# Will this change to a Trainium2 kernel pass its check?

The kernel runs 3 model parts in a row (gte, moonl, ernie) on the 8 cores of one Trainium2 chip. It is written with Tile and Bass and kept as a source tree under src/, which a build step joins into one file. The check builds it, runs it in the instruction-level simulator with the race detector on, and compares the outputs with a reference. The source before the change passes.

## The change

~~~diff
--- a/src/common/exchange.py
+++ b/src/common/exchange.py
@@ -8,4 +8,7 @@
     send(cc, sem, out, mine, "repeat", "R p f -> S p R f")
 def scatter(cc, sem, out, mine):
     send(cc, sem, out, mine, "rearrange", "R p S f -> S p R f")
+def credit(cc, sem):
+    told = cc.remote_sem_update_broadcast(cc.sems[sem])
+    cc.wait_inc(cc.sems[sem], told.ins.remote_sem_inc(), block_collective=True)
 
--- a/src/ernie/load.py
+++ b/src/ernie/load.py
@@ -44,7 +44,8 @@
             else:
                 nc.vector.wait_ge(s.pe[0], i + 1)
                 nc.vector.tensor_copy(p.kt[:, u, :], both[:, 0:1408]).then_inc(s.dve[0], 1)
-        done[(s.pe[0], n)] = whole(*(p.k[u] for u in seqs), c.ident, *a.pair[2:4])
+        done[(s.pe[0], n)] = whole(*(p.k[u] for u in seqs), c.ident, *a.pair[2 : 2 + min(2, n)])
         done[(s.dve[0], (n + 1) // 2)] = whole(p.kt, a.pair[2])
-        done[(s.act[0], n // 2)] = whole(p.kt, a.pair[3])
+        if n > 1:
+            done[(s.act[0], n // 2)] = whole(p.kt, a.pair[3])
 
--- a/src/ernie/mix.py
+++ b/src/ernie/mix.py
@@ -18,6 +18,7 @@
     parts, stat, done = p.z_all[:].rearrange("p (b g) (k i) -> p g b k i", g=2, k=8), a.bank(2)[:, 0:24], {}
     with tc.tile_critical(name="ernie_norm", done=done):
         clock.keep(nc, c, a.bank(3), 4)
+        nc.sync.wait_ge(s.dve[0], 1)
         nc.vector.tensor_tensor(p.z[:].rearrange("p k (b i) -> p b k i", b=4), parts[:, 0], parts[:, 1], OP.add).then_inc(s.dve[0], 1)
         nc.scalar.wait_ge(s.dve[0], 1)
         nc.scalar.activation(p.sq[:], p.z[:], ACT.Square).then_inc(s.act[0], 1)
--- a/src/gte/attend.py
+++ b/src/gte/attend.py
@@ -4,8 +4,9 @@
 from src.gte.config import SCALE, TILE_COL, TILE_ROWS
 from src.gte.project import GROUPS, angles, chunk
 OP, ACT, AX = mybir.AluOpType, mybir.ActivationFunctionType, mybir.AxisListType
-LATE_BANK = (6, 7, 6, 7, 6, 7)
-ORDER = "S0 S1 L0 S2 L1 T0 S3 L2 T1 S4 L3 T2 S5 L4 T3 L5 S6 M0 M1 M2 T4 S7 M3 T5 S8 M4 T6 M5 T7 M6 T8 M7 M8"
+LATE_BANK = (6, 7, 6, 4, 7, 6)
+LATE_COUNT = (1, 2, 4, 3, 5, 6)
+ORDER = "L0 L1 S0 S1 L3 S2 T0 S3 L2 T1 S4 L4 T2 S5 L5 T3 S6 M0 M1 M2 T4 S7 M3 T5 S8 M4 T6 M5 T7 M6 T8 M7 M8"
 PARTS = ((0, 3, 6, slice(0, 320)), (1, 6, 7, slice(0, 320)), (2, 8, 6, slice(0, 256)), (2, 9, 7, slice(256, 320)))
 def tile_scores(nc, p, a, s, n):
     h, i = n // 3, n % 3
@@ -20,8 +21,8 @@
     last.then_inc(s.pe[0], 1)
 def late_projection(nc, c, p, a, s, n):
     bank = a.bank(LATE_BANK[n])
-    if n >= 2:
-        nc.tensor.wait_ge((s.dve[3], s.dve[3], s.dve[3], s.act[2])[n - 2], (2, 4, 6, 1)[n - 2])
+    if n in (2, 4, 5):
+        nc.tensor.wait_ge(s.dve[3], {2: 2, 4: 4, 5: 6}[n])
     if n < 3:
         chunk(nc, p, bank[:, 0:320], GROUPS[n][1], GROUPS[n][2], 1).then_inc(s.pe[3], 1)
         return
@@ -39,6 +40,8 @@
     rows, out, one = TILE_ROWS[i], turned_tile(a, n), dict(stop=True, skip_group_check=True)
     q = slice(TILE_COL[i], TILE_COL[i] + rows)
     nc.tensor.wait_ge(s.dve[1], n + 1)
+    if n == 0:
+        nc.tensor.wait_ge(s.act[2], 1)
     if n < 7:
         nc.tensor.wait_ge(s.act[0], n)
     for j in range(5):
@@ -74,7 +77,7 @@
     _, what, cols = GROUPS[g]
     (b, cs), third = angles(p, what), a.bank(LATE_BANK[g])[:, 0:320]
     t = p.t[2 * (g % 2) : 2 * (g % 2) + 2]
-    nc.vector.wait_ge(s.pe[3], g + 1)
+    nc.vector.wait_ge(s.pe[3], LATE_COUNT[g])
     if g == 2:
         nc.vector.wait_ge(s.pool[0], 1)
     stt(t[0][0:64, :], third[0:64], b[0:64, 1:2], cs[0:64, 0, cols], OP.add, OP.mult).then_inc(s.dve[3], 1)
@@ -103,13 +106,14 @@
     for k in range(1, 4):
         scaled(nc, p, a, s, k)
 def weights(nc, p, a, s):
+    values(nc, p, a, s, 0)
     for n in range(9):
         h, i = n // 3, n % 3
         nc.scalar.wait_ge(s.pe[1], n + 1)
         out = p.pt[h][:, :, TILE_COL[i] : TILE_COL[i] + TILE_ROWS[i]]
         nc.scalar.activation(out, turned_tile(a, n), ACT.Exp, scale=SCALE).then_inc(s.act[0], 1)
-        if n in (1, 2, 3):
-            values(nc, p, a, s, n - 1)
+        if n in (1, 2):
+            values(nc, p, a, s, n)
         for k in ((0,) if n == 4 else (1,) if n == 6 else (2, 3) if n == 8 else ()):
             h, tiles, bank, cols = PARTS[k]
             nc.scalar.wait_ge(s.pe[2], tiles)
@@ -119,7 +123,7 @@
 def values(nc, p, a, s, n):
     j = 2 * n
     tiles = min(2, 5 - j)
-    nc.scalar.wait_ge(s.pe[3], n + 4)
+    nc.scalar.wait_ge(s.pe[3], LATE_COUNT[n + 3])
     src = a.bank(LATE_BANK[n + 3])[:, 0 : 256 * tiles].rearrange("p (j n) -> p j n", j=tiles)[:, :, 0:192].rearrange("p j (h e) -> p j h e", h=3)
     nc.scalar.copy(p.va[:, j : j + tiles, :, 0:64], src).then_inc(s.act[2], 1)
 def scaled(nc, p, a, s, k):
@@ -138,7 +142,7 @@
         done[(s.pe[0], 9)] = whole(*p.qz, *p.kt, *a.pair[0:2])
         done[(s.pe[1], 9)] = whole(*p.qz, *p.kt, c.ones, *p.diag, *a.pair[0:3])
         done[(s.pe[2], 9)] = whole(p.va, *p.pt, a.pair[3])
-        done[(s.pe[3], 6)] = whole(p.wk, p.wq, p.wv, p.xt, p.xq, p.bv, a.pair[3])
+        done[(s.pe[3], 6)] = whole(p.wk, p.wq, p.wv, p.xt, p.xq, p.bv, *a.pair[2:4])
         done[(s.dve[0], 9)] = whole(p.negm, *a.pair[0:2])
         done[(s.dve[1], 9)] = whole(c.ident, p.negm, *p.diag)
         done[(s.dve[2], 2)] = whole(p.mix_send[0])
@@ -147,5 +151,5 @@
         done[(s.pool[0], 2)] = whole(p.kt[1], *p.t)
         done[(s.act[0], 9)] = whole(*p.pt, *a.pair[0:3])
         done[(s.act[1], 8)] = whole(*p.rec, a.pair[3])
-        done[(s.act[2], 3)] = whole(p.va, a.pair[3])
+        done[(s.act[2], 3)] = whole(p.va, *a.pair[2:4])
 
--- a/src/gte/project.py
+++ b/src/gte/project.py
@@ -1,6 +1,7 @@
 from concourse import mybir
 from src.common import stream
 from src.common.order import whole
+from src.gte.rows import half
 OP = mybir.AluOpType
 GROUPS = ((0, "k", slice(0, 320)), (2, "k", slice(320, 640)), (4, "q", slice(0, 320)))
 def chunk(nc, p, out, what, cols, m):
@@ -10,8 +11,21 @@
     return last
 def angles(p, what):
     return (p.bcol[:, 3:6], p.cst) if what == "k" else (p.bcol[:, 0:3], p.csq)
+def turn_angles(nc, c, p, a, s, pid):
+    for i in range(2):
+        bank = a.bank_bf(5 + i)[:, 0:640]
+        for t in range(5):
+            last = nc.tensor.transpose(bank[:, 128 * t : 128 * t + 128], p.cs4[:, i, t, :], c.ident[:])
+        last.then_inc(s.pe[2], 1)
+        out = p.cst[:, i : i + 1, :].rearrange("p o (s i) -> p o s i", i=80)
+        nc.scalar.wait_ge(s.pe[2], 1 + i)
+        nc.scalar.copy(out[:, 0, :, 64:80], bank[:, 0:128].rearrange("p (s i) -> p s i", i=16)).then_inc(s.act[0], 1)
+        nc.scalar.copy(out[:, 0, :, 0:64], bank[:, 128:640].rearrange("p (s i) -> p s i", i=64)).then_inc(s.act[0], 1)
+    nc.vector.wait_ge(s.act[0], 4)
+    nc.vector.tensor_copy(p.csq[:].rearrange("p k (s i) -> p k s i", i=40), half(p.cst[:], pid)).then_inc(s.dve[2], 1)
 def turns(nc, p, a, s):
     stt = nc.vector.scalar_tensor_tensor
+    nc.vector.wait_ge(s.dve[2], 2)
     for g, (first, what, cols) in enumerate(GROUPS):
         b, cs = angles(p, what)
         t = p.t[2 * (g % 2) : 2 * (g % 2) + 2]
@@ -34,8 +48,7 @@
     last.then_inc(s.pe[1], 1)
     nc.vector.wait_ge(s.pe[1], 1)
     nc.vector.tensor_copy(p.bcol[:], a.bank(7)[:, 0:6]).then_inc(s.dve[2], 1)
-    nc.vector.wait_ge(s.dve[2], 1)
-def run(tc, nc, c, p, a, s, loads):
+def run(tc, nc, c, p, a, s, pid, loads):
     done = {}
     with tc.tile_critical(name="gte_project", done=done):
         stream.issue(nc, s.load, loads)
@@ -43,15 +56,20 @@
         nc.gpsimd.memset(p.va[:, :, :, 64:128], 1.0).then_inc(s.pool[1], 1)
         for first, what, cols in GROUPS:
             for i, m in enumerate((0, 2)):
+                if first + i == 5:
+                    nc.tensor.wait_ge(s.act[0], 2)
                 chunk(nc, p, a.bank(first + i)[:, 0:320], what, cols, m).then_inc(s.pe[0], 1)
                 if first == i == 0:
                     biases(nc, c, p, a, s)
+                    turn_angles(nc, c, p, a, s, pid)
         turns(nc, p, a, s)
         done[(s.pe[0], 6)] = whole(p.wk, p.wq, p.xt, p.xq, *a.pair[0:3])
         done[(s.dve[0], 4)] = whole(*a.pair[0:2])
-        done[(s.dve[0], 6)] = whole(p.bcol, p.cst, p.csq, a.pair[2])
+        done[(s.dve[0], 6)] = whole(p.cst, p.csq, a.pair[2])
         done[(s.pe[1], 1)] = whole(p.brow, c.ones, a.pair[3])
-        done[(s.dve[2], 1)] = whole(p.bcol, a.pair[3])
+        done[(s.pe[2], 2)] = whole(p.cs4, c.ident, *a.pair[2:4])
+        done[(s.act[0], 4)] = whole(p.cst, *a.pair[2:4])
+        done[(s.dve[2], 2)] = whole(p.bcol, p.csq, a.pair[3])
         done[(s.dve[1], 1)] = whole(p.qz[0])
         done[(s.dve[1], 2)] = whole(p.qz[1], *p.t)
         done[(s.pool[0], 2)] = whole(p.kt[0], *p.t)
--- a/src/gte/rows.py
+++ b/src/gte/rows.py
@@ -12,6 +12,8 @@
 def own_order(t, ap):
     blocks = ap.rearrange("p k (s i) -> p k s i", i=80)
     return blocks[:, :, :, 64:80] if t == 0 else blocks[:, :, 2 * t - 2 : 2 * t, 0:64]
+def half(ap, pid):
+    return ap.rearrange("p k (s i) -> p k s i", i=80)[:, :, :, bass.ds(40 * (pid % 2), 40)]
 def split(t, ap):
     return ap.rearrange("p k (s i) -> p k s i", i=16 if t == 0 else 64)
 def swap_halves(engine, w):
@@ -37,16 +39,6 @@
         else:
             nc.vector.wait_ge(turned, t + 1)
             nc.vector.tensor_copy(out, src).then_inc(s.dve[0], 1)
-    nc.tensor.wait_ge(ready, 5)
-    for i in range(2):
-        bank = a.bank_bf(5 + i)[:, 0:640]
-        for t in range(5):
-            last = nc.tensor.transpose(bank[:, 128 * t : 128 * t + 128], p.cs4[:, i, t, :], c.ident[:])
-        last.then_inc(turned, 1)
-        out = p.cst[:, i : i + 1, :].rearrange("p o (s i) -> p o s i", i=80)
-        nc.scalar.wait_ge(turned, 6 + i)
-        nc.scalar.copy(out[:, 0, :, 64:80], bank[:, 0:128].rearrange("p (s i) -> p s i", i=16)).then_inc(s.act[0], 1)
-        nc.scalar.copy(out[:, 0, :, 0:64], bank[:, 128:640].rearrange("p (s i) -> p s i", i=64)).then_inc(s.act[0], 1)
 def spread_angles(nc, p, s):
     cos, sin = (p.cs4[:, i].rearrange("p t (h two e) -> p t h two e", two=2, e=32) for i in range(2))
     flat = p.cs4[:, 0].rearrange("p t (q e) -> p t q e", e=32)
@@ -71,11 +63,9 @@
     for half, t in ((slice(64, 128), p.qz[0]), (slice(0, 64), p.qz[1]), (slice(64, 128), p.qz[2]), (slice(64, 128), p.kt[1]), (slice(0, 128), p.negm)):
         nc.vector.memset(t[half, :], 0.0).then_inc(s.dve[2], 1)
 def pick(nc, p, s, pid):
-    nc.vector.wait_ge(s.act[0], 6)
+    nc.vector.wait_ge(s.act[0], 2)
     nc.vector.wait_ge(s.dve[0], 3)
-    half = lambda ap: ap.rearrange("p k (s i) -> p k s i", i=80)[:, :, :, bass.ds(40 * (pid % 2), 40)]
-    nc.vector.tensor_copy(p.xq[:].rearrange("p k (s i) -> p k s i", i=40), half(p.xt[:])).then_inc(s.dve[1], 1)
-    nc.vector.tensor_copy(p.csq[:].rearrange("p k (s i) -> p k s i", i=40), half(p.cst[:])).then_inc(s.dve[1], 1)
+    nc.vector.tensor_copy(p.xq[:].rearrange("p k (s i) -> p k s i", i=40), half(p.xt[:], pid)).then_inc(s.dve[1], 1)
 def run(tc, nc, c, p, a, s, ins, pid):
     todo, done = loads(p, ins), {}
     with tc.tile_critical(name="gte_rows", done=done):
@@ -95,12 +85,11 @@
         done[(s.angle[0], 16)] = done[(s.angle[1], 16)] = whole(p.cs)
         done[(s.pool[0], 5)] = whole(c.ones, c.ident, p.cs, p.cs4)
         done[(s.pool[1], 4)] = whole(p.wq)
-        done[(s.pe[0], 7)] = whole(p.rows, c.ident, p.cs4, c.ones, *a.pair)
+        done[(s.pe[0], 5)] = whole(p.rows, c.ident, c.ones, *a.pair)
         done[(s.act[0], 2)] = whole(p.xt, a.pair[1], a.pair[0])
-        done[(s.act[0], 6)] = whole(p.cst, *a.pair[2:4])
         done[(s.dve[0], 3)] = whole(p.xt, *a.pair[0:3])
         done[(s.dve[1], 4)] = whole(p.wk)
         done[(s.dve[1], 8)] = whole(p.brow)
-        done[(s.dve[1], 10)] = whole(p.xq, p.csq)
+        done[(s.dve[1], 9)] = whole(p.xq)
         done[(s.dve[2], 5)] = whole(*p.qz, p.kt[1], p.negm)
 
--- a/src/moonl/attend.py
+++ b/src/moonl/attend.py
@@ -66,10 +66,9 @@
         nc.scalar.activation(out, a.bank(3 + n % 3)[:, 0 : 128 * i + 128], ACT.Exp, scale=SCALE).then_inc(s.act[0], 1)
         if n in (4, 5):
             nc.scalar.wait_ge(s.pe[2], n - 1)
-            inverse(nc, s, p.rec[n - 4][:, 0, :], a.bank(n + 2)[64:128, 256:512], 2 * n - 7)
+            inverse(nc, s, p.rec[0][:, n - 4, :], a.bank(n + 2)[64:128, 256:512], 2 * n - 7)
     nc.scalar.wait_ge(s.pe[2], 8)
-    for h in range(2):
-        inverse(nc, s, p.rec[h][:, 1, :], a.bank(2)[64:128, 256 * h : 256 * h + 256], 2 * h + 5)
+    inverse(nc, s, p.rec[1][:].rearrange("p h q -> p (h q)"), a.bank(2)[64:128], 5)
 def inverse(nc, s, out, total, first):
     nc.scalar.activation(out, total, ACT.Ln).then_inc(s.act[1], 1)
     nc.scalar.wait_ge(s.act[1], first)
@@ -77,10 +76,10 @@
 def scaled(nc, p, a, s):
     for k in range(4):
         h, late = k % 2, k < 2
-        nc.vector.wait_ge(s.act[1], 2 * k + 2)
+        nc.vector.wait_ge(s.act[1], min(2 * k + 2, 6))
         out = p.mix_send[64 * h : 64 * h + 64].rearrange("p s i -> p (s i)")[:, 256 if late else 0 : 512 if late else 256]
         src = a.bank(6 + h)[0:64, 256:512] if late else a.bank(2)[0:64, 256 * h : 256 * h + 256]
-        nc.vector.tensor_tensor(out, src, p.rec[h][:, k // 2, :], OP.mult).then_inc(s.dve[2], 1)
+        nc.vector.tensor_tensor(out, src, p.rec[k // 2][:, h, :], OP.mult).then_inc(s.dve[2], 1)
 def run(tc, nc, c, p, a, s, loads):
     done = {}
     with tc.tile_critical(name="moonl_attend", done=done):
@@ -97,5 +96,5 @@
         done[(s.dve[1], 8)] = whole(c.ident, p.negm, *p.diag)
         done[(s.dve[2], 4)] = whole(p.mix_send, *p.rec, a.pair[1], a.pair[3])
         done[(s.act[0], 8)] = whole(*p.pt, *a.pair[1:3])
-        done[(s.act[1], 8)] = whole(*p.rec, a.pair[1], a.pair[3])
+        done[(s.act[1], 6)] = whole(*p.rec, a.pair[1], a.pair[3])
 
--- a/src/moonl/project.py
+++ b/src/moonl/project.py
@@ -4,7 +4,6 @@
 OP = mybir.AluOpType
 def matmuls(nc, c, p, a, s):
     h, lk = ([t[:].rearrange("p r (k i) -> p r k i", k=3) for t in ts] for ts in (p.h_all, [p.lk_all]))
-    clock.keep(nc, c, a.bank(0), 4)
     for piece in range(2):
         for m in (1, 0):
             for k in range(3 * piece, 3 * piece + 3):
@@ -19,6 +18,7 @@
         for k in range(2):
             last = nc.tensor.matmul(out, lk[0][:, r, k, :], p.lift4[:, k, 128:256], start=r < 2 and k == 0, stop=k == 1, skip_group_check=True)
     last.then_inc(s.pe[0], 1)
+    clock.keep(nc, c, a.bank(7), 8)
 def plain_parts(nc, p, a, s):
     for n, bank, out in ((2, 0, p.qt), (3, 2, p.kt)):
         nc.scalar.wait_ge(s.pe[0], n)
@@ -56,7 +56,8 @@
         matmuls(nc, c, p, a, s)
         plain_parts(nc, p, a, s)
         turned_parts(nc, p, a, s)
-        done[(s.pe[0], 4)] = whole(c.ones, p.wq4, *p.h_all, p.lift4, p.lk_all, *a.pair[0:2])
+        done[(s.pe[0], 4)] = whole(p.wq4, *p.h_all, p.lift4, p.lk_all, *a.pair[0:2])
+        done[(s.pe[0], 4)] += whole(c.ones, a.pair[3])
         done[(s.act[0], 5)] = whole(*p.qt, *p.kt, p.va, *a.pair[0:2])
         done[(s.dve[0], 6)] = whole(*p.qt, *p.kt, *p.t, p.cos, p.sin, p.lk_all, *a.pair[0:2])
 
--- a/src/schedule.py
+++ b/src/schedule.py
@@ -28,14 +28,14 @@
     c, g, m, e = consts.place(a), gte_plan.place(a), moonl_plan.place(a), ernie_plan.place(a)
     y0_dram, y1_dram = nc.dram_tensor("y0_gathered", [8, 80, 768], BF), nc.dram_tensor("y1_gathered", [8, 64, 1024], BF)
     landing = [t[:] for t in (*g.mix, *g.x1_all, *g.y_all, y0_dram, *m.h_all, m.lk_all, m.mix, *m.h2_all, *m.y_all, y1_dram, e.x_all, e.z_all, e.y_all)]
-    with tc.manual_schedule(), exchange.opened(tc, landing, 22) as cc:
+    with tc.manual_schedule(), exchange.opened(tc, landing, 24) as cc:
         program(tc, nc, ins, outs, cc, a, s, c, g, m, e, y0_dram, y1_dram)
 def program(tc, nc, ins, outs, cc, a, s, c, g, m, e, y0_dram, y1_dram):
     pid = nc.vector.partition_id()
     nc.scalar.preload_act_table_set("natural_log_exp_and_others")
     gte_rows.run(tc, nc, c, g, a, s, ins, pid)
     consts.masks(tc, nc, c, s)
-    gte_project.run(tc, nc, c, g, a, s, gte_mix.loads(g, ins) + gte_ffn.loads(g, ins))
+    gte_project.run(tc, nc, c, g, a, s, pid, gte_mix.loads(g, ins) + gte_ffn.loads(g, ins))
     moonl_ffn_loads = moonl_load.ffn_loads(m, ins)
     gte_attend.run(tc, nc, c, g, a, s, moonl_load.loads(m, ins) + ernie_load.angle_loads(e, ins) + consts.loads(c, ins) + moonl_ffn_loads[0:2])
     for i in range(2):
@@ -59,29 +59,32 @@
     exchange.gather(cc, 9, m.lk_all[:], m.lk[:].rearrange("p k i -> p (k i)"))
     gte_finish.rows(tc, nc, c, g, a, s)
     moonl_project.pads(tc, nc, m, s)
-    ernie_load.turn_keys(tc, nc, c, e, a, s, (0, 1))
-    moonl_project.run(tc, nc, c, m, a, s, values[0:2] + ernie_load.weight_loads(e, ins, "qkv"))
+    ernie_load.turn_keys(tc, nc, c, e, a, s, (0,))
+    moonl_project.run(tc, nc, c, m, a, s, values[0:1] + ernie_load.weight_loads(e, ins, "qkv"))
+    exchange.credit(cc, 22)
     exchange.send(cc, 10, y0_dram[:], g.y0_rows[:], "repeat", "R p f -> S R p f")
     moonl_attend.run(tc, nc, c, m, a, s, [])
     exchange.scatter(cc, 11, m.mix[:], m.mix_send[:])
-    ernie_load.turn_keys(tc, nc, c, e, a, s, (2, 3))
-    moonl_mix.run(tc, nc, c, m, a, s, g.y0, values[2:4] + ernie_load.weight_loads(e, ins, ("gate",)))
+    ernie_load.turn_keys(tc, nc, c, e, a, s, (1, 2))
+    moonl_mix.run(tc, nc, c, m, a, s, g.y0, values[1:3] + ernie_load.weight_loads(e, ins, ("gate",)))
     for q in range(2):
         exchange.scatter(cc, 12 + q, m.h2_all[q][:], m.h2_send[q][:])
-    ernie_load.turn_keys(tc, nc, c, e, a, s, (4, 5))
-    moonl_ffn.run(tc, nc, m, a, s, ernie_load.weight_loads(e, ins, "o") + values[4:6])
+    ernie_load.turn_keys(tc, nc, c, e, a, s, (3,))
+    moonl_ffn.run(tc, nc, m, a, s, ernie_load.weight_loads(e, ins, "o") + values[3:4])
     for q in range(4):
         exchange.scatter(cc, 14 + q, m.y_all[q][:], m.y_send[q][:])
     gte_finish.store(nc, y0_dram, outs[0])
+    ernie_load.turn_keys(tc, nc, c, e, a, s, (4, 5))
     moonl_finish.run(tc, nc, c, m, a, s, e.x_send)
     exchange.scatter(cc, 18, e.x_all[:], e.x_send[:])
     moonl_finish.rows(tc, nc, c, m, a, s)
-    ernie_enter.run(tc, nc, c, e, a, s, ernie_load.weight_loads(e, ins, ("up", "down")))
+    ernie_enter.run(tc, nc, c, e, a, s, values[4:6] + ernie_load.weight_loads(e, ins, ("up", "down")))
+    exchange.credit(cc, 23)
+    exchange.send(cc, 19, y1_dram[:], m.y1_rows[:], "repeat", "R p f -> S R p f")
     ernie_attend.run(tc, nc, c, e, a, s)
     ernie_mix.part(tc, nc, c, e, a, s)
     exchange.gather(cc, 20, e.z_all[:], e.z_part[:])
     ernie_mix.normed(tc, nc, c, e, a, s)
-    exchange.send(cc, 19, y1_dram[:], m.y1_rows[:], "repeat", "R p f -> S R p f")
     nc.sync.dma_start(out=outs[1][:].rearrange("(r p) f -> r p f", r=8), in_=y1_dram[:])
     ernie_ffn.run(tc, nc, e, a, s)
     exchange.gather(cc, 21, e.y_all[:], e.y_part[:])
~~~

## Review

The diff reorders the late projections in src/gte/attend.py: LATE_BANK, LATE_COUNT, ORDER and several wait counts all change there. Starting from that hunk, this read asks which engine writes each late bank, which semaphore each wait uses, and which bank the score tiles and turned tiles occupy in the source before the change.

~~~text
$ cat -n src/gte/attend.py | sed -n '1,80p'
1	from concourse import mybir
2	from src.common import stream
3	from src.common.order import whole
4	from src.gte.config import SCALE, TILE_COL, TILE_ROWS
5	from src.gte.project import GROUPS, angles, chunk
6	OP, ACT, AX = mybir.AluOpType, mybir.ActivationFunctionType, mybir.AxisListType
7	LATE_BANK = (6, 7, 6, 7, 6, 7)
8	ORDER = "S0 S1 L0 S2 L1 T0 S3 L2 T1 S4 L3 T2 S5 L4 T3 L5 S6 M0 M1 M2 T4 S7 M3 T5 S8 M4 T6 M5 T7 M6 T8 M7 M8"
9	PARTS = ((0, 3, 6, slice(0, 320)), (1, 6, 7, slice(0, 320)), (2, 8, 6, slice(0, 256)), (2, 9, 7, slice(256, 320)))
10	def tile_scores(nc, p, a, s, n):
11	    h, i = n // 3, n % 3
12	    rows, col, out = TILE_ROWS[i], TILE_COL[i], a.pair[n % 2]
13	    if n >= 2:
14	        nc.tensor.wait_ge(s.dve[0], n - 1)
15	    if n == 6:
16	        nc.tensor.wait_ge(s.dve[3], 7)
17	        nc.tensor.wait_ge(s.pool[0], 2)
18	    for lo, hi in ((0, 512), (512, 640)):
19	        last = nc.tensor.matmul(out[0:rows, lo:hi], p.qz[h][:, col : col + rows], p.kt[h // 2][:, lo:hi], start=True, stop=True)
20	    last.then_inc(s.pe[0], 1)
21	def late_projection(nc, c, p, a, s, n):
22	    bank = a.bank(LATE_BANK[n])
23	    if n >= 2:
24	        nc.tensor.wait_ge((s.dve[3], s.dve[3], s.dve[3], s.act[2])[n - 2], (2, 4, 6, 1)[n - 2])
25	    if n < 3:
26	        chunk(nc, p, bank[:, 0:320], GROUPS[n][1], GROUPS[n][2], 1).then_inc(s.pe[3], 1)
27	        return
28	    for j in range(2 * (n - 3), min(5, 2 * (n - 3) + 2)):
29	        out = bank[:, 256 * (j % 2) : 256 * (j % 2) + 192]
30	        for k in range(6):
31	            nc.tensor.matmul(out, p.xt[:, k, 128 * j : 128 * j + 128], p.wv[:, k, :], start=k == j % 2 == 0, stop=False, skip_group_check=True)
32	        last = nc.tensor.matmul(out, c.ones[0:1, :], p.bv[:], start=False, stop=True, skip_group_check=True)
33	    last.then_inc(s.pe[3], 1)
34	def turned_tile(a, n):
35	    rows = TILE_ROWS[n % 3]
36	    return a.pair[(2, 1, 0)[max(0, n - 6)]][:, 0 : 5 * rows].rearrange("p (j q) -> p j q", j=5)
37	def turned_scores(nc, c, p, a, s, n):
38	    h, i = n // 3, n % 3
39	    rows, out, one = TILE_ROWS[i], turned_tile(a, n), dict(stop=True, skip_group_check=True)
40	    q = slice(TILE_COL[i], TILE_COL[i] + rows)
41	    nc.tensor.wait_ge(s.dve[1], n + 1)
42	    if n < 7:
43	        nc.tensor.wait_ge(s.act[0], n)
44	    for j in range(5):
45	        nc.tensor.matmul(out[:, j], p.kt[h // 2][:, 128 * j : 128 * j + 128], p.qz[h][:, q], start=j * rows in (0, 512), **one)
46	    for blocks in ((slice(0, 4), slice(4, 5)) if rows == 128 else (slice(0, 5),)):
47	        shift = p.diag[h][:, q].unsqueeze(1).broadcast_to([128, blocks.stop - blocks.start, rows])
48	        last = nc.tensor.matmul(out[:, blocks], c.ones[:], shift, start=False, **one)
49	    last.then_inc(s.pe[1], 1)
50	def mix(nc, p, a, s, n):
51	    h, i = n // 3, n % 3
52	    q = slice(TILE_COL[i], TILE_COL[i] + TILE_ROWS[i])
53	    if n == 0:
54	        nc.tensor.wait_ge(s.act[2], 3)
55	    if n in (6, 8):
56	        nc.tensor.wait_ge(s.dve[2], n // 2 - 2)
57	    nc.tensor.wait_ge(s.act[0], n + 1)
58	    for j in range(5):
59	        last = nc.tensor.matmul(a.bank(7 if n == 8 else 6 + h % 2)[:, q], p.va[:, j, h, :], p.pt[h][:, j, q], start=j == 0, stop=True, skip_group_check=True)
60	    last.then_inc(s.pe[2], 1)
61	def matmuls(nc, c, p, a, s):
62	    for step in ORDER.split():
63	        n = int(step[1])
64	        if step[0] == "S":
65	            tile_scores(nc, p, a, s, n)
66	        elif step[0] == "L":
67	            late_projection(nc, c, p, a, s, n)
68	        elif step[0] == "T":
69	            turned_scores(nc, c, p, a, s, n)
70	        else:
71	            mix(nc, p, a, s, n)
72	def late_turn(nc, p, a, s, g):
73	    stt = nc.vector.scalar_tensor_tensor
74	    _, what, cols = GROUPS[g]
75	    (b, cs), third = angles(p, what), a.bank(LATE_BANK[g])[:, 0:320]
76	    t = p.t[2 * (g % 2) : 2 * (g % 2) + 2]
77	    nc.vector.wait_ge(s.pe[3], g + 1)
78	    if g == 2:
79	        nc.vector.wait_ge(s.pool[0], 1)
80	    stt(t[0][0:64, :], third[0:64], b[0:64, 1:2], cs[0:64, 0, cols], OP.add, OP.mult).then_inc(s.dve[3], 1)
~~~

Lines 21 to 49 show that T0 writes a.pair[2]; with the diff's LATE_BANK, L3 now writes bank 4. Hazards so far: L3 against T0 in bank 4, L2, L4 and L5 overwriting banks 6 and 7, and mix, with M0 in bank 6 and M3 in bank 7. This read asks in which order DVE, Pool and Activation issue their halves of those waits.

~~~text
$ cat -n src/gte/attend.py | sed -n '72,151p'
72	def late_turn(nc, p, a, s, g):
73	    stt = nc.vector.scalar_tensor_tensor
74	    _, what, cols = GROUPS[g]
75	    (b, cs), third = angles(p, what), a.bank(LATE_BANK[g])[:, 0:320]
76	    t = p.t[2 * (g % 2) : 2 * (g % 2) + 2]
77	    nc.vector.wait_ge(s.pe[3], g + 1)
78	    if g == 2:
79	        nc.vector.wait_ge(s.pool[0], 1)
80	    stt(t[0][0:64, :], third[0:64], b[0:64, 1:2], cs[0:64, 0, cols], OP.add, OP.mult).then_inc(s.dve[3], 1)
81	    stt(t[1][0:64, :], third[64:128], b[64:128, 1:2], cs[64:128, 1, cols], OP.add, OP.mult).then_inc(s.dve[3], 1)
82	    if what == "k":
83	        nc.gpsimd.wait_ge(s.dve[3], 2 * g + 2)
84	        nc.gpsimd.tensor_tensor(p.kt[1][0:64, cols], t[0][0:64, :], t[1][0:64, :], OP.add).then_inc(s.pool[0], 1)
85	    else:
86	        nc.vector.wait_ge(s.dve[3], 6)
87	        nc.vector.tensor_tensor(p.qz[2][0:64, :], t[0][0:64, :], t[1][0:64, :], OP.add).then_inc(s.dve[3], 1)
88	def maxima(nc, c, p, a, s):
89	    for n in range(10):
90	        if n < 9:
91	            rows = TILE_ROWS[n % 3]
92	            nc.vector.wait_ge(s.pe[0], n + 1)
93	            nc.vector.tensor_reduce(p.negm[0:rows, n : n + 1], a.pair[n % 2][0:rows, 0:640], AX.X, OP.max, negate=True).then_inc(s.dve[0], 1)
94	        if n >= 1:
95	            h, i = (n - 1) // 3, (n - 1) % 3
96	            nc.vector.wait_ge(s.dve[0], n)
97	            out = p.diag[h][:, TILE_COL[i] : TILE_COL[i] + TILE_ROWS[i]]
98	            nc.vector.tensor_scalar(out, c.ident[:, 0 : TILE_ROWS[i]], p.negm[:, n - 1 : n], None, OP.mult).then_inc(s.dve[1], 1)
99	        if 1 <= n <= 3:
100	            late_turn(nc, p, a, s, n - 1)
101	        if n == 8:
102	            scaled(nc, p, a, s, 0)
103	    for k in range(1, 4):
104	        scaled(nc, p, a, s, k)
105	def weights(nc, p, a, s):
106	    for n in range(9):
107	        h, i = n // 3, n % 3
108	        nc.scalar.wait_ge(s.pe[1], n + 1)
109	        out = p.pt[h][:, :, TILE_COL[i] : TILE_COL[i] + TILE_ROWS[i]]
110	        nc.scalar.activation(out, turned_tile(a, n), ACT.Exp, scale=SCALE).then_inc(s.act[0], 1)
111	        if n in (1, 2, 3):
112	            values(nc, p, a, s, n - 1)
113	        for k in ((0,) if n == 4 else (1,) if n == 6 else (2, 3) if n == 8 else ()):
114	            h, tiles, bank, cols = PARTS[k]
115	            nc.scalar.wait_ge(s.pe[2], tiles)
116	            nc.scalar.activation(p.rec[h][:, cols], a.bank(bank)[64:128, cols], ACT.Ln).then_inc(s.act[1], 1)
117	            nc.scalar.wait_ge(s.act[1], 2 * k + 1)
118	            nc.scalar.activation(p.rec[h][:, cols], p.rec[h][:, cols], ACT.Exp, scale=-1.0).then_inc(s.act[1], 1)
119	def values(nc, p, a, s, n):
120	    j = 2 * n
121	    tiles = min(2, 5 - j)
122	    nc.scalar.wait_ge(s.pe[3], n + 4)
123	    src = a.bank(LATE_BANK[n + 3])[:, 0 : 256 * tiles].rearrange("p (j n) -> p j n", j=tiles)[:, :, 0:192].rearrange("p j (h e) -> p j h e", h=3)
124	    nc.scalar.copy(p.va[:, j : j + tiles, :, 0:64], src).then_inc(s.act[2], 1)
125	def scaled(nc, p, a, s, k):
126	    h, _, bank, cols = PARTS[k]
127	    nc.vector.wait_ge(s.act[1], 2 * k + 2)
128	    out = p.mix_send[h // 2][64 * (h % 2) : 64 * (h % 2) + 64].rearrange("p s i -> p (s i)")
129	    nc.vector.tensor_tensor(out[:, cols], a.bank(bank)[0:64, cols], p.rec[h][:, cols], OP.mult).then_inc(s.dve[2], 1)
130	def run(tc, nc, c, p, a, s, loads):
131	    done = {}
132	    with tc.tile_critical(name="gte_attend", done=done):
133	        stream.issue(nc, s.load, loads)
134	        stream.list_done(done, s.load, loads)
135	        matmuls(nc, c, p, a, s)
136	        maxima(nc, c, p, a, s)
137	        weights(nc, p, a, s)
138	        done[(s.pe[0], 9)] = whole(*p.qz, *p.kt, *a.pair[0:2])
139	        done[(s.pe[1], 9)] = whole(*p.qz, *p.kt, c.ones, *p.diag, *a.pair[0:3])
140	        done[(s.pe[2], 9)] = whole(p.va, *p.pt, a.pair[3])
141	        done[(s.pe[3], 6)] = whole(p.wk, p.wq, p.wv, p.xt, p.xq, p.bv, a.pair[3])
142	        done[(s.dve[0], 9)] = whole(p.negm, *a.pair[0:2])
143	        done[(s.dve[1], 9)] = whole(c.ident, p.negm, *p.diag)
144	        done[(s.dve[2], 2)] = whole(p.mix_send[0])
145	        done[(s.dve[2], 4)] = whole(p.mix_send[1], *p.rec, a.pair[3])
146	        done[(s.dve[3], 7)] = whole(p.bcol, p.cst, p.csq, *p.t, p.qz[2], a.pair[3])
147	        done[(s.pool[0], 2)] = whole(p.kt[1], *p.t)
148	        done[(s.act[0], 9)] = whole(*p.pt, *a.pair[0:3])
149	        done[(s.act[1], 8)] = whole(*p.rec, a.pair[3])
150	        done[(s.act[2], 3)] = whole(p.va, a.pair[3])
~~~

Lines 88 to 124 answer the order question: DVE runs late_turn 0, 1, 2 after S1, S2, S3; with the new ORDER the LATE_COUNT values 1, 2, 4 and 3, 5, 6 match the PE sequence, so banks 6, 7 and 4 keep reader waits. Next hazard, from the project.py hunk: which banks and semaphores do biases, turns and the moved turn_angles share?

~~~text
$ cat -n src/gte/project.py | sed -n '1,60p'
1	from concourse import mybir
2	from src.common import stream
3	from src.common.order import whole
4	OP = mybir.AluOpType
5	GROUPS = ((0, "k", slice(0, 320)), (2, "k", slice(320, 640)), (4, "q", slice(0, 320)))
6	def chunk(nc, p, out, what, cols, m):
7	    w, x = (p.wk, p.xt) if what == "k" else (p.wq, p.xq)
8	    for k in range(6):
9	        last = nc.tensor.matmul(out, w[:, k, 128 * m : 128 * m + 128], x[:, k, cols], start=k == 0, stop=k == 5)
10	    return last
11	def angles(p, what):
12	    return (p.bcol[:, 3:6], p.cst) if what == "k" else (p.bcol[:, 0:3], p.csq)
13	def turns(nc, p, a, s):
14	    stt = nc.vector.scalar_tensor_tensor
15	    for g, (first, what, cols) in enumerate(GROUPS):
16	        b, cs = angles(p, what)
17	        t = p.t[2 * (g % 2) : 2 * (g % 2) + 2]
18	        if g == 2:
19	            nc.vector.wait_ge(s.pool[0], 1)
20	        for i, col in enumerate((0, 2)):
21	            nc.vector.wait_ge(s.pe[0], 2 * g + i + 1)
22	            stt(t[i][:], a.bank(first + i)[:, 0:320], b[:, col : col + 1], cs[:, i, cols], OP.add, OP.mult).then_inc(s.dve[0], 1)
23	        if what == "k":
24	            nc.gpsimd.wait_ge(s.dve[0], 2 * g + 2)
25	            nc.gpsimd.tensor_tensor(p.kt[0][:, cols], t[0][:], t[1][:], OP.add).then_inc(s.pool[0], 1)
26	    nc.vector.wait_ge(s.dve[0], 6)
27	    for h in range(2):
28	        half = slice(64 * h, 64 * h + 64)
29	        nc.vector.tensor_tensor(p.qz[h][half, :], p.t[0][half, :], p.t[1][half, :], OP.add).then_inc(s.dve[1], 1)
30	def biases(nc, c, p, a, s):
31	    for m in range(6):
32	        row = p.brow[:, m // 3, 128 * (m % 3) : 128 * (m % 3) + 128]
33	        last = nc.tensor.matmul(a.bank(7)[:, m : m + 1], row, c.ones[0:1, 0:1], start=m == 0, stop=True, skip_group_check=True)
34	    last.then_inc(s.pe[1], 1)
35	    nc.vector.wait_ge(s.pe[1], 1)
36	    nc.vector.tensor_copy(p.bcol[:], a.bank(7)[:, 0:6]).then_inc(s.dve[2], 1)
37	    nc.vector.wait_ge(s.dve[2], 1)
38	def run(tc, nc, c, p, a, s, loads):
39	    done = {}
40	    with tc.tile_critical(name="gte_project", done=done):
41	        stream.issue(nc, s.load, loads)
42	        stream.list_done(done, s.load, loads)
43	        nc.gpsimd.memset(p.va[:, :, :, 64:128], 1.0).then_inc(s.pool[1], 1)
44	        for first, what, cols in GROUPS:
45	            for i, m in enumerate((0, 2)):
46	                chunk(nc, p, a.bank(first + i)[:, 0:320], what, cols, m).then_inc(s.pe[0], 1)
47	                if first == i == 0:
48	                    biases(nc, c, p, a, s)
49	        turns(nc, p, a, s)
50	        done[(s.pe[0], 6)] = whole(p.wk, p.wq, p.xt, p.xq, *a.pair[0:3])
51	        done[(s.dve[0], 4)] = whole(*a.pair[0:2])
52	        done[(s.dve[0], 6)] = whole(p.bcol, p.cst, p.csq, a.pair[2])
53	        done[(s.pe[1], 1)] = whole(p.brow, c.ones, a.pair[3])
54	        done[(s.dve[2], 1)] = whole(p.bcol, a.pair[3])
55	        done[(s.dve[1], 1)] = whole(p.qz[0])
56	        done[(s.dve[1], 2)] = whole(p.qz[1], *p.t)
57	        done[(s.pool[0], 2)] = whole(p.kt[0], *p.t)
58	        done[(s.pool[1], 1)] = whole(p.va)
~~~

Lines 13 to 58 show DVE waiting on pe[0] for banks 0 to 5 and on pe[1] for bank 7. The diff adds transposes in banks 5 and 6 and Activation copies out of them, with waits on pe[2], act[0] and dve[2] that match their counts. Hazard opened by the move: cs4 now lives into gte_project, where csq is now written, and whose loads stream in. This grep asks where cs4, cst, csq and the moonl rec tiles are placed.

~~~text
$ grep -rnE 'cs4|csq|cst\b|xq\b|"rec|rec =|z_part|pe\[2\], 2|y0_rows|y1_rows|kt = |def place' src
src/gte/project.py:7:    w, x = (p.wk, p.xt) if what == "k" else (p.wq, p.xq)
src/gte/project.py:12:    return (p.bcol[:, 3:6], p.cst) if what == "k" else (p.bcol[:, 0:3], p.csq)
src/gte/project.py:50:        done[(s.pe[0], 6)] = whole(p.wk, p.wq, p.xt, p.xq, *a.pair[0:3])
src/gte/project.py:52:        done[(s.dve[0], 6)] = whole(p.bcol, p.cst, p.csq, a.pair[2])
src/gte/rows.py:44:            last = nc.tensor.transpose(bank[:, 128 * t : 128 * t + 128], p.cs4[:, i, t, :], c.ident[:])
src/gte/rows.py:46:        out = p.cst[:, i : i + 1, :].rearrange("p o (s i) -> p o s i", i=80)
src/gte/rows.py:51:    cos, sin = (p.cs4[:, i].rearrange("p t (h two e) -> p t h two e", two=2, e=32) for i in range(2))
src/gte/rows.py:52:    flat = p.cs4[:, 0].rearrange("p t (q e) -> p t q e", e=32)
src/gte/rows.py:77:    nc.vector.tensor_copy(p.xq[:].rearrange("p k (s i) -> p k s i", i=40), half(p.xt[:])).then_inc(s.dve[1], 1)
src/gte/rows.py:78:    nc.vector.tensor_copy(p.csq[:].rearrange("p k (s i) -> p k s i", i=40), half(p.cst[:])).then_inc(s.dve[1], 1)
src/gte/rows.py:96:        done[(s.pool[0], 5)] = whole(c.ones, c.ident, p.cs, p.cs4)
src/gte/rows.py:98:        done[(s.pe[0], 7)] = whole(p.rows, c.ident, p.cs4, c.ones, *a.pair)
src/gte/rows.py:100:        done[(s.act[0], 6)] = whole(p.cst, *a.pair[2:4])
src/gte/rows.py:104:        done[(s.dve[1], 10)] = whole(p.xq, p.csq)
src/gte/plan.py:3:def place(a):
src/gte/plan.py:15:    p.cs4 = a.at("kv", 8320, "gte_cs4", [128, 2, 5, 128])
src/gte/plan.py:17:    p.xq = a.at("kv", 18560, "gte_xq", [128, 6, 320])
src/gte/plan.py:18:    p.cst = a.at("kv", 22400, "gte_cst", [128, 2, 640])
src/gte/plan.py:19:    p.csq = a.at("kv", 24960, "gte_csq", [128, 2, 320])
src/gte/plan.py:20:    p.kt = [a.at("kv", 26240 + 1280 * i, f"gte_kt{i}", [128, 640]) for i in range(2)]
src/gte/plan.py:27:    p.rec = [a.at("act", 9600 + 1280 * h, f"gte_rec{h}", [64, 320], F32) for h in range(3)]
src/gte/plan.py:42:    p.y0_rows = a.at("act", 35584, "gte_y0_rows", [80, 768])
src/gte/finish.py:33:        nc.vector.tensor_copy(p.y0_rows[:], bank[0:80, 0:768]).then_inc(s.dve[0], 1)
src/gte/finish.py:35:        done[(s.dve[0], 1)] = whole(p.y0_rows, a.pair[3])
src/gte/attend.py:141:        done[(s.pe[3], 6)] = whole(p.wk, p.wq, p.wv, p.xt, p.xq, p.bv, a.pair[3])
src/gte/attend.py:146:        done[(s.dve[3], 7)] = whole(p.bcol, p.cst, p.csq, *p.t, p.qz[2], a.pair[3])
src/ernie/mix.py:14:        nc.vector.tensor_copy(p.z_part[:], z).then_inc(s.dve[0], 1)
src/ernie/mix.py:16:        done[(s.dve[0], 1)] = whole(p.z_part, a.pair[0])
src/ernie/plan.py:3:def place(a):
src/ernie/plan.py:13:    p.kt = a.at("kv", 16896, "ernie_kt", [128, 6, 1408])
src/ernie/plan.py:29:    p.pn, p.tot, p.rec, p.o, p.o2 = (a.at("act", 31616 + 192 * i, f"ernie_{n}", [128, 48], F32) for i, n in enumerate(("pn", "tot", "rec", "o", "o2")))
src/ernie/plan.py:31:    p.z_part = a.at("act", 32672, "ernie_z_part", [128, 48], F32)
src/moonl/plan.py:3:def place(a):
src/moonl/plan.py:29:    p.kt = [a.at("act", 2048 + 1024 * h, f"moonl_kt{h}", [128, 512]) for h in range(2)]
src/moonl/plan.py:35:    p.rec = [a.at("act", 17472 + 2048 * h, f"moonl_rec{h}", [64, 2, 256], F32) for h in range(2)]
src/moonl/plan.py:48:    p.y1_rows = a.at("act", 0, "moonl_y1_rows", [64, 1024])
src/moonl/finish.py:36:        nc.vector.tensor_copy(p.y1_rows[:], bank[0:64]).then_inc(s.dve[0], 1)
src/moonl/finish.py:38:        done[(s.dve[0], 1)] = whole(p.y1_rows, a.pair[3])
src/schedule.py:64:    exchange.send(cc, 10, y0_dram[:], g.y0_rows[:], "repeat", "R p f -> S R p f")
src/schedule.py:82:    exchange.gather(cc, 20, e.z_all[:], e.z_part[:])
(43 lines in all)
~~~

The grep placed gte_cs4 at kv 8320, cst at 22400, csq at 24960, moonl rec at act 17472, y0_rows at act 35584 and y1_rows at act 0; the placement of bcol was not printed, and z_part is at act 32672. Following the cs4 placement, this read of src/gte/plan.py asks which gte tiles share the cs4 bytes.

~~~text
$ cat -n src/gte/plan.py | sed -n '1,50p'
1	from types import SimpleNamespace
2	from src.common.arena import BF, F32
3	def place(a):
4	    p = SimpleNamespace()
5	    p.wq = a.at("w0", 0, "gte_wq", [128, 6, 384])
6	    p.wk = a.at("w0", 4608, "gte_wk", [128, 6, 384])
7	    p.wv = a.at("w0", 9216, "gte_wv", [128, 6, 192])
8	    p.wo_a = a.at("w0", 11520, "gte_wo_a", [128, 4, 768])
9	    p.wo_b = a.at("w0", 17664, "gte_wo_b", [64, 4, 768])
10	    p.gate = a.at("w0", 23808, "gte_gate", [128, 6, 768])
11	    p.up = a.at("w0", 33024, "gte_up", [128, 6, 768])
12	    p.down = a.at("w0", 42240, "gte_down", [128, 6, 768])
13	    p.rows = a.at("kv", 0, "gte_rows", [128, 5, 768])
14	    p.cs = a.at("kv", 7680, "gte_cs", [128, 2, 5, 32])
15	    p.cs4 = a.at("kv", 8320, "gte_cs4", [128, 2, 5, 128])
16	    p.xt = a.at("kv", 10880, "gte_xt", [128, 6, 640])
17	    p.xq = a.at("kv", 18560, "gte_xq", [128, 6, 320])
18	    p.cst = a.at("kv", 22400, "gte_cst", [128, 2, 640])
19	    p.csq = a.at("kv", 24960, "gte_csq", [128, 2, 320])
20	    p.kt = [a.at("kv", 26240 + 1280 * i, f"gte_kt{i}", [128, 640]) for i in range(2)]
21	    p.va = a.at("kv", 28800, "gte_va", [128, 5, 3, 128])
22	    p.brow = a.at("kv", 32640, "gte_brow", [1, 2, 384])
23	    p.bv = a.at("kv", 34176, "gte_bv", [1, 192])
24	    p.bcol = a.at("kv", 34560, "gte_bcol", [128, 6], F32)
25	    p.xown = a.at("kv", 34592, "gte_xown", [128, 6, 80])
26	    p.pt = [a.at("act", 3200 * i, f"gte_pt{i}", [128, 5, 320]) for i in range(3)]
27	    p.rec = [a.at("act", 9600 + 1280 * h, f"gte_rec{h}", [64, 320], F32) for h in range(3)]
28	    p.diag = [a.at("act", 13440 + 640 * i, f"gte_diag{i}", [128, 320]) for i in range(3)]
29	    p.negm = a.at("act", 15360, "gte_negm", [128, 16], F32)
30	    p.qz = [a.at("act", 15424 + 640 * h, f"gte_qz{h}", [128, 320]) for h in range(3)]
31	    p.mix_send = [a.at("act", 17344, "gte_mix_send0", [128, 8, 40]), a.at("act", 17984, "gte_mix_send1", [64, 8, 40])]
32	    p.t = [a.at("act", 18624 + 1280 * i, f"gte_t{i}", [128, 320], F32) for i in range(4)]
33	    p.mix = [a.at("rx", 17408, "gte_mix0", [128, 8, 40]), a.at("rx", 18048, "gte_mix1", [64, 8, 40])]
34	    p.zb = a.at("act", 23744, "gte_zb", [128, 6, 80])
35	    p.c = a.at("act", 24704, "gte_c", [128, 6, 80], F32)
36	    p.sq = a.at("act", 26624, "gte_sq", [128, 6, 80])
37	    p.r = a.at("act", 27584, "gte_r", [128, 80], F32)
38	    p.n = a.at("act", 27904, "gte_n", [128, 6, 80], F32)
39	    p.x1 = a.at("act", 29824, "gte_x1", [128, 6, 80])
40	    p.x1_send = [a.at("act", 30784 + 1920 * q, f"gte_x1_send{q}", [128, 8, 120]) for q in range(2)]
41	    p.y0 = a.at("act", 34624, "gte_y0", [128, 6, 80])
42	    p.y0_rows = a.at("act", 35584, "gte_y0_rows", [80, 768])
43	    p.x1_all = [a.at("rx", 1920 * q, f"gte_x1_all{q}", [128, 8, 120]) for q in range(2)]
44	    p.act = [a.at("act", 1280 * i, f"gte_act{i}", [128, 320], F32) for i in range(2)]
45	    p.hid = a.at("act", 2560, "gte_hid", [128, 6, 320])
46	    p.y_send = [a.at("act", 6400 + 1280 * q, f"gte_y_send{q}", [128, 8, 80]) for q in range(3)]
47	    p.y_all = [a.at("rx", 4096 + 1280 * q, f"gte_y_all{q}", [128, 8, 80]) for q in range(3)]
48	    return p
~~~

The plan shows cs4 spanning kv 8320 up to xt at 10880 with no other gte tile there, so that placement does not clash within gte. From the diff, exchange.credit, clock.keep and the wait_ge on nc.sync are the open names. This grep asks how src/common opens the exchange semaphores, what keep issues, and where semaphores are reset.

~~~text
$ grep -rnE 'def |sem|wait|clear|matmul|return|remote|yield|with ' src/common
src/common/clock.py:1:def keep(nc, c, bank, n):
src/common/clock.py:4:        last = nc.tensor.matmul(bank, c.ones[:], wide, start=True, stop=True)
src/common/clock.py:5:    return last
src/common/norm.py:3:def sum_features(nc, c, out, squares, order):
src/common/norm.py:5:        last = nc.tensor.matmul(out, c.ones[:], squares[:, chunk, :], start=i == 0, stop=i == len(order) - 1)
src/common/norm.py:6:    return last
src/common/norm.py:7:def over_chunks(ap, chunks):
src/common/norm.py:8:    return ap.unsqueeze(1).broadcast_to([ap.shape[0], chunks, ap.shape[1]])
src/common/norm.py:9:def over_rows(columns, rows):
src/common/norm.py:10:    return columns.unsqueeze(2).broadcast_to([columns.shape[0], columns.shape[1], rows])
src/common/norm.py:11:def rsqrt(nc, s, out, total, eps, act):
src/common/norm.py:13:    nc.scalar.wait_ge(s.act[0], act + 1)
src/common/norm.py:16:def layer_norm(nc, s, c, z, t, gain, bias, eps, stat, out, pe, act, dve):
src/common/norm.py:18:    nc.scalar.wait_ge(s.pe[0], pe)
src/common/norm.py:20:    nc.tensor.wait_ge(s.act[0], act + 1)
src/common/norm.py:22:    nc.vector.wait_ge(s.act[0], act + 1)
src/common/norm.py:24:    nc.vector.wait_ge(s.pe[0], pe + 1)
src/common/norm.py:25:    nc.vector.wait_ge(s.dve[0], dve + 1)
src/common/norm.py:27:    nc.scalar.wait_ge(s.dve[0], dve + 2)
src/common/norm.py:29:    nc.vector.wait_ge(s.dve[0], dve + 2)
src/common/norm.py:31:    nc.tensor.wait_ge(s.act[0], act + 2)
src/common/norm.py:33:    nc.scalar.wait_ge(s.pe[0], pe + 2)
src/common/norm.py:35:    nc.vector.wait_ge(s.act[0], act + 4)
src/common/norm.py:36:    nc.vector.wait_ge(s.dve[0], dve + 3)
src/common/norm.py:41:        nc.vector.wait_ge(s.dve[0], dve + 4 + i)
src/common/arena.py:13:    def __init__(self, nc):
src/common/arena.py:17:    def at(self, region, offset, name, shape, dtype=BF):
src/common/arena.py:23:        return self.nc.alloc_sbuf_tensor_at(name, shape, dtype, offset=self.base + start + offset)
src/common/arena.py:24:    def bank(self, i):
src/common/arena.py:25:        return self.pair[i // 2][:, 512 * (i % 2) : 512 * (i % 2) + 512]
src/common/arena.py:26:    def bank_bf(self, i):
src/common/arena.py:27:        return self.bank(i).bitcast(BF)
src/common/stream.py:2:def issue(nc, ring, loads):
src/common/stream.py:5:            nc.sync.wait_ge(ring[i % RING], 16 * (i // RING))
src/common/stream.py:7:def there(ring, i):
src/common/stream.py:8:    return ring[i % RING], 16 * (i // RING + 1)
src/common/stream.py:9:def list_done(done, ring, loads):
src/common/stream.py:12:def by_rows(w):
src/common/stream.py:13:    return w.rearrange("(c p) n -> p c n", p=128)
src/common/stream.py:14:def whole_weight(t, w):
(69 lines in all)
~~~

The printed lines show keep issuing matmuls and returning the last one, and stream waits on nc.sync for its ring; src/common/exchange.py had its lines beyond the cut, so the exchange and reset questions stay open. This read of the file from the first hunk asks how send increments and waits on cc.sems.

~~~text
$ cat -n src/common/exchange.py | sed -n '1,40p'
1	ALL = [list(range(8))]
2	def opened(tc, landing, sems):
3	    return tc.collective(replica_groups=ALL, shared_outs=landing, sems=sems)
4	def send(cc, sem, out, mine, form, pattern):
5	    n = cc.remote_dma_broadcast_einops(out, mine, remote_sem=cc.sems[sem], **{form: pattern})
6	    cc.wait_inc(cc.sems[sem], n, acquire=[out])
7	def gather(cc, sem, out, mine):
8	    send(cc, sem, out, mine, "repeat", "R p f -> S p R f")
9	def scatter(cc, sem, out, mine):
10	    send(cc, sem, out, mine, "rearrange", "R p S f -> S p R f")
~~~

send issues one remote broadcast per semaphore and then wait_inc with acquire on the landing tile, so the new credit differs by waiting without acquire and with block_collective. From the credit hunk, this grep in lib/concourse asks where remote_sem_update_broadcast, remote_sem_inc and block_collective are defined, and where the wait sits.

~~~text
$ grep -rnE 'block_collective|remote_sem_update_broadcast|def remote_sem_inc|def wait_inc|def tile_critical|def remote_sem_update' lib/concourse
(library or docs, not printed)
~~~

The grep pointed to lib/concourse/tile.py lines 727 to 806 for wait_inc and 1256 for the broadcast, and to lib/concourse/open_sends.py line 656 for a rule on sends. From the credit hunk, this read of the wait_inc definition asks where a wait with block_collective=True is executed.

~~~text
$ cat -n lib/concourse/tile.py | sed -n '727,806p'
(library or docs, not printed)
~~~

The wait_inc lines show that with block_collective=True the wait is executed on Pool; in the diff, credit traces its signal before that wait. Next hazard, from the schedule hunk: turn_keys (4, 5) now follows moonl_ffn, so those keys live longer. This grep asks what shares their bytes outside act, and whether PE waits on act[1].

~~~text
$ grep -rnE 'a\.at\("[^a].*(ernie|moonl)_|tensor\.wait_ge\(s\.act\[1\]' src
src/ernie/plan.py:5:    p.wq = a.at("w0", 16384, "ernie_wq", [128, 8, 1024])
src/ernie/plan.py:6:    p.wk = a.at("w0", 32768, "ernie_wk", [128, 8, 128])
src/ernie/plan.py:7:    p.wv = a.at("w0", 34816, "ernie_wv", [128, 8, 128])
src/ernie/plan.py:8:    p.wo = a.at("w1", 0, "ernie_wo", [128, 8, 1024])
src/ernie/plan.py:9:    p.gate = a.at("w0", 36864, "ernie_gate", [128, 8, 384])
src/ernie/plan.py:10:    p.up = a.at("w0", 43008, "ernie_up", [128, 8, 384])
src/ernie/plan.py:11:    p.down = a.at("w0", 49152, "ernie_down", [128, 3, 1024])
src/ernie/plan.py:12:    p.v = a.at("kv", 0, "ernie_v", [128, 6, 11, 128])
src/ernie/plan.py:13:    p.kt = a.at("kv", 16896, "ernie_kt", [128, 6, 1408])
src/ernie/plan.py:14:    p.k = [a.at("kv", 2816 * u, f"ernie_k{u}", [128, 11, 128]) for u in range(6)]
src/ernie/plan.py:16:    p.x_all = a.at("rx", 8192, "ernie_x_all", [128, 8, 48])
src/ernie/plan.py:32:    p.z_all = a.at("rx", 8960, "ernie_z_all", [128, 8, 48], F32)
src/ernie/plan.py:39:    p.y_all = a.at("rx", 10496, "ernie_y_all", [128, 8, 192])
src/ernie/plan.py:42:    p.cs = a.at("const", 2720, "ernie_cs", [2, 64])
src/ernie/plan.py:43:    p.cs2 = a.at("const", 2848, "ernie_cs2", [2, 128])
src/ernie/plan.py:44:    p.cols = a.at("const", 3104, "ernie_cols", [128, 2], F32)
src/ernie/plan.py:45:    p.turn_a = a.at("const", 3136, "ernie_turn_a", [128, 128])
src/moonl/plan.py:5:    p.wq = a.at("w1", 0, "moonl_wq", [128, 8, 192])
src/moonl/plan.py:6:    p.wq4 = a.at("w1", 3072, "moonl_wq4", [128, 6, 256])
src/moonl/plan.py:7:    p.wkv = a.at("w1", 6144, "moonl_wkv", [128, 8, 288])
src/moonl/plan.py:8:    p.wkv4 = a.at("w1", 10752, "moonl_wkv4", [128, 6, 320])
src/moonl/plan.py:9:    p.lift = a.at("w1", 14592, "moonl_lift", [128, 2, 256])
src/moonl/plan.py:10:    p.lift4 = a.at("w1", 15616, "moonl_lift4", [128, 2, 256])
src/moonl/plan.py:11:    p.gate = a.at("w1", 16640, "moonl_gate", [128, 8, 704])
src/moonl/plan.py:12:    p.up = a.at("w1", 27904, "moonl_up", [128, 8, 704])
src/moonl/plan.py:13:    p.down = a.at("w1", 39168, "moonl_down", [128, 6, 1024])
src/moonl/plan.py:14:    p.wo = a.at("w0", 0, "moonl_wo", [128, 8, 1024])
src/moonl/plan.py:26:    p.h_all = [a.at("rx", 8192 + 3072 * q, f"moonl_h_all{q}", [128, 8, 192]) for q in range(2)]
src/moonl/plan.py:27:    p.lk_all = a.at("rx", 14336, "moonl_lk_all", [128, 8, 192])
src/moonl/plan.py:37:    p.mix = a.at("rx", 17408, "moonl_mix", [128, 8, 64])
src/moonl/plan.py:42:    p.h2_all = [a.at("rx", 2048 * q, f"moonl_h2_all{q}", [128, 8, 128]) for q in range(2)]
src/moonl/plan.py:46:    p.y_all = [a.at("rx", 4096 + 1024 * q, f"moonl_y_all{q}", [128, 8, 64]) for q in range(4)]
~~~

The keys ernie_k sit at kv 2816 times u, under ernie_v, and no moonl tile printed is in kv; no literal PE wait on act[1] printed. Open: the nc.sync wait in ernie_norm, and keep after the last pe[0] increment. The earlier lib grep pointed to tile_rust.pyi line 849; what does tile_critical promise about semaphores and done?

~~~text
$ cat -n lib/concourse/tile_rust.pyi | sed -n '849,928p'
(library or docs, not printed)
~~~

Of tile_critical those stub lines gave the signature alone, so the rule on semaphores, on done and on late work stays open. From the hunks in src/ernie/mix.py and src/moonl/project.py, this grep in docs asks what a critical section does at entry and exit for engines that only wait, and for accesses after the listed count.

~~~text
$ grep -rnE 'tile_critical|critical section|done=|`done`|done\[|boundary' docs
(library or docs, not printed)
~~~

The docs lines say that the counts in done start at zero when the section is entered. That fits the new nc.sync wait and leaves keep resting on PE order. Still not shown: the rule in open_sends.py and the moonl banks after keep. Does the whole change pass the check?

## Verdict

1. The change reorders gte late projections, moves the angle transposes into gte_project, splits ernie key turning, merges moonl inverses, moves keep and a send, and adds two credits.
2. gte_attend: PE order gives pe[3] counts L0=1, L1=2, L3=3, L2=4, L4=5, L5=6, equal to LATE_COUNT. Bank 6 is rewritten after dve[3] 2 (L2) and 6 (L5), bank 7 after 4 (L4). T0 overwrites bank 4 after act[2] 1; M0 waits act[2] 3 (line 54). DVE lines 89-100 supply each dve[3] count after S1, S2, S3, so no cycle appears.
3. gte_project: bank 5 is rewritten after act[0] 2, csq waits act[0] 4, turns waits dve[2] 2. cs4 at kv 8320 ends at xt, 10880.
4. Keys: ernie_k and ernie_v share kv; each values slice follows its turn_keys.
5. moonl: act[1] counts 2, 4, 6 match the merged inverse in the diff.
6. nc.sync wait: done values count from section entry, so an older dve[0] count likely cannot meet it.
7. Weightiest: keep runs after pe[0] 4 on bank 7, uncovered by done; the next bank 7 writer is likely PE, in order. moonl_attend's PE code was not read, so this stays open.
8. Credits: each core signals before its Pool wait; the rule in open_sends.py was not read and stays open, likely harmless.

Forecast: passes.

## The check

~~~text
tile_stack_gte_moonl_ernie.py: 35 modules, 1657 lines
Relative error of output 0 in the simulator: 3.588e-03
Relative error of output 1 in the simulator: 6.526e-03
Relative error of output 2 in the simulator: 8.407e-03
1 passed
~~~

## What the pass rests on

The run passed with all three outputs within tolerance, so it did not fire any hazard, but that output does not show why. The choice on which bank 4 rests is the T0 wait on act[2] from the src/gte/attend.py hunk. Does the kernel fail when that wait alone is taken away?

In src/gte/attend.py L3 now writes the first values projection to bank 4, half of a.pair[2], and the Activation copy in values(0) reads it there. T0 then writes turned scores over the same columns. Its wait on act[2] at 1 orders that overwrite behind the copy; its wait on dve[1] at 1 follows the DVE tensor_scalar that writes diag and says nothing of Activation. Without the act[2] wait the PE write and the Activation read of a.pair[2] are unordered, so the race detector should report them.

~~~diff
--- a/src/gte/attend.py
+++ b/src/gte/attend.py
@@ -40,8 +40,6 @@
     rows, out, one = TILE_ROWS[i], turned_tile(a, n), dict(stop=True, skip_group_check=True)
     q = slice(TILE_COL[i], TILE_COL[i] + rows)
     nc.tensor.wait_ge(s.dve[1], n + 1)
-    if n == 0:
-        nc.tensor.wait_ge(s.act[2], 1)
     if n < 7:
         nc.tensor.wait_ge(s.act[0], n)
     for j in range(5):
~~~

Data race: the race detector likely raises RaceCondition for PE matmuls of T0 writing bank 4 of pair[2] against the Activation copy of values(0) reading it, in the gte_attend section of src/gte/attend.py.

~~~text
tile_stack_gte_moonl_ernie.py: 35 modules, 1655 lines
E   concourse.bass_interp.WorkerRaceCondition: Worker process crashed during simulation: 1 (exit code 1), 2 (exit code 1), 3 (exit code 1), 4 (exit code 1), 5 (exit code 1), 6 (exit code 1), 7 (exit code 1), 8 (exit code 1)
E   Worker 1 raised bass_rust.PsumBankConflict: PSUM bank conflict (core 0): Activation READ(pair2) and the earlier PE WRITE(pair2) both use PSUM bank 4, partitions 0-31, and nothing orders them: the earlier instruction is PE instruction #121 and engine Activation is only synchronized with PE instructions through #118. Two engines may not access one 2048-byte PSUM bank within the same 32-partition quadrant at the same time, reads included and whether or not their bytes overlap (here partitions 0-127 on PE and 0-127 on Activation): the bank is one single-ported RAM per partition and the hardware does not arbitrate. On trn2 the NEFF runs to completion and NRT reports TRAINIUM_NC_ERROR_TYPE_PSUM_COLLISION (NRT_EXEC_COMPLETED_WITH_ERR, code 1004), a colliding read can return corrupted data and a colliding Activation or DVE write is mostly dropped; measured for every pairing of a PE write, an Activation read or write and a DVE read or write in one block, clean across quadrants and across banks. Order the two with a semaphore wait, or put them on different banks. (neuron-cc's scheduler fen
E   Prior Instruction I-606 :  PE Matmult wait:S[act0]>=6 out=[dt.float32@pair2_set:[[1024, 128], [1, 128]]] in=[dt.bfloat16@timed_kernel/gte_qz0_139_set:[[320, 128], [1, 128]], dt.bfloat16@timed_kernel/gte_kt0_122_set:[[640, 128], [1, 128]]] start_tensor_calc=True stop_tensor_calc=True tile_size=(128, 128) tile_position=(0, 0)  layer=timed_kernel
E   Current Instruction I-848 : ACT TensorCopy wait:S[pe0]>=11 out=[dt.bfloat16@timed_kernel/gte_va_124_set:[[1920, 128], [128, 6], [1, 64]]] in=[dt.float32@pair2_set:[[1024, 128], [256, 2], [1, 192]]]  update:S[act2]++1 layer=timed_kernel
E   Prior WRITE AP: PhysicalAccessPattern(ap=[[1024, 128], [1, 128]], offset=0, dtype=dt.float32, dynamic_ap_info=None, memref='pair2', memsetref='pair2_set', shape_register=None, bass_ap=None)
E   Current READ AP: PhysicalAccessPattern(ap=[[1024, 128], [256, 2], [1, 192]], offset=0, dtype=dt.float32, dynamic_ap_info=None, memref='pair2', memsetref='pair2_set', shape_register=None, bass_ap=None)
E   Prior Instruction Traceback:
E     File "test_sim_stack_gte_moonl_ernie.py", line 1161, in test_tile_stack_gte_moonl_ernie
E       _rtest()
E     File "test_sim_stack_gte_moonl_ernie.py", line 867, in test_tile_stack_gte_moonl_ernie
E       _ret = tile_stack_gte_moonl_ernie_kernel(tc, ins, outs)
E     File "src/main.py:8, in tile_stack_gte_moonl_ernie_kernel
E       schedule__run(tc, ins, outs)
E     File "src/schedule.py:32, in schedule__run
E       schedule__program(tc, nc, ins, outs, cc, a, s, c, g, m, e, y0_dram, y1_dram)
E     File "src/schedule.py:40, in schedule__program
E       gte_attend__run(tc, nc, c, g, a, s, moonl_load__loads(m, ins) + ernie_load__angle_loads(e, ins) + common_consts__loads(c, ins) + moonl_ffn_loads[0:2])
E     File "src/gte/attend.py:137, in gte_attend__run
E       gte_attend__matmuls(nc, c, p, a, s)
E     File "src/gte/attend.py:70, in gte_attend__matmuls
E       gte_attend__turned_scores(nc, c, p, a, s, n)
E     File "src/gte/attend.py:46, in gte_attend__turned_scores
E       nc.tensor.matmul(out[:, j], p.kt[h // 2][:, 128 * j : 128 * j + 128], p.qz[h][:, q], start=j * rows in (0, 512), **one)
E   Current Instruction Traceback:
E     File "test_sim_stack_gte_moonl_ernie.py", line 1161, in test_tile_stack_gte_moonl_ernie
E       _rtest()
E     File "test_sim_stack_gte_moonl_ernie.py", line 867, in test_tile_stack_gte_moonl_ernie
E       _ret = tile_stack_gte_moonl_ernie_kernel(tc, ins, outs)
E     File "src/main.py:8, in tile_stack_gte_moonl_ernie_kernel
E       schedule__run(tc, ins, outs)
E     File "src/schedule.py:32, in schedule__run
E       schedule__program(tc, nc, ins, outs, cc, a, s, c, g, m, e, y0_dram, y1_dram)
E     File "src/schedule.py:40, in schedule__program
E       gte_attend__run(tc, nc, c, g, a, s, moonl_load__loads(m, ins) + ernie_load__angle_loads(e, ins) + common_consts__loads(c, ins) + moonl_ffn_loads[0:2])
E     File "src/gte/attend.py:139, in gte_attend__run
E       gte_attend__weights(nc, p, a, s)
E     File "src/gte/attend.py:107, in gte_attend__weights
E       gte_attend__values(nc, p, a, s, 0)
E     File "src/gte/attend.py:126, in gte_attend__values
E       nc.scalar.copy(p.va[:, j : j + tiles, :, 0:64], src).then_inc(s.act[2], 1)
E   (The other workers' errors are in this exception's `raised`, and on stderr.)
1 failed
~~~

## Why

In src/gte/attend.py the change puts L3's values projection in bank 4, half of a.pair[2], which T0 then overwrites. T0's wait on act[2] at 1 places its PE matmuls behind the Activation copy in values(0). The changed kernel passed; with that wait alone removed, worker 1 raised PsumBankConflict on bank 4, naming a turned_scores matmul and that copy. The runs do not isolate the credits, the moved keep or the other hunks.

The forecast for that removal slipped on the error's name: it said RaceCondition, while worker 1 raised PsumBankConflict for the pair it had named.

In both passing versions, the first PE write that reuses the bank of L3's projection waits for act[2] at 1 (L5 in bank 7 before, T0 in bank 4 after), and removing T0's wait from the changed version failed.

Read before the verdict: src/gte/attend.py:1-80, src/gte/attend.py:72-151, src/gte/project.py:1-60, src/gte/plan.py:1-50, src/common/exchange.py:1-40, lib/concourse/tile.py:727-806, lib/concourse/tile_rust.pyi:849-928.
